# Will this change to a Trainium2 kernel pass its check?

The kernel runs 3 model parts in a row (falcon3, mt5d, qwen306) on the 8 cores of one Trainium2 chip. It is written with Tile and Bass and kept as a source tree under src/, which a build step joins into one file. The check builds it, runs it in the instruction-level simulator with the race detector on, and compares the outputs with a reference. The source before the change passes.

## The change

~~~diff
--- a/src/common/consts.py
+++ b/src/common/consts.py
@@ -30,8 +30,8 @@
         self.rows = take("rows", [R + 2, 256], BF16)
         self.cols = take("cols", [128, 4, R + 2], F32)
         self.table = k.nc.inline_tensor(per_core_table(), "t_core")
-        self.all = (self.gap, self.ident_f, self.ident, self.ones_f, self.ones, self.causal, self.turn, self.pair,
-                    self.key_at, self.eps, self.rows, self.cols)
+        self.first = (self.gap, self.ident_f, self.ident, self.ones_f, self.ones, self.causal, self.pair, self.key_at, self.eps)
+        self.second = (self.gap, self.ident_f, self.ident, self.ones_f, self.causal, self.turn, self.pair, self.rows, self.cols)
         self.at, at = {}, 0
         for name, n in ROWS:
             self.at[name] = (at, at + n)
--- a/src/common/exchange.py
+++ b/src/common/exchange.py
@@ -21,6 +21,14 @@
         self.send(dst, src, block, repeat=pattern)
     def scatter(self, dst, src, pattern, block=False):
         self.send(dst, src, block, rearrange=pattern)
+    def to_pair(self, dst, slot, src):
+        sem = self.free.pop(0)
+        for arm in self.tc.SwitchCoreId([mybir.EngineType.Pool], n=ARMS):
+            rank = arm.logical % 8
+            for target in (rank, rank ^ 1):
+                to = core_of(arm, target)
+                self.cc.remote_dma(slot(rank % 2), src, remote_sem=sem, pid=to.pnc, routing_id=to.rid, dma_engine_mask=route(arm, rank, target))
+            self.cc.wait_inc(sem, sum(route(arm, r, rank).bit_count() for r in (rank, rank ^ 1)), acquire=[dst])
     def to_first(self, dst, slot, src):
         sem = self.free.pop(0)
         for arm in self.tc.SwitchCoreId([mybir.EngineType.Pool], n=ARMS):
--- a/src/common/shards.py
+++ b/src/common/shards.py
@@ -1,10 +1,9 @@
 ALL = ("core_a", "core_b", "hbm")
-KV = ("core_a", "core_b")
 QUARTER = ("core_b", "hbm")
 HALF = ("core_a",)
 def spec():
     falcon3 = {
-        "falcon3_w_q": (None, ALL), "falcon3_w_k": (None, KV), "falcon3_w_v": (None, KV),
+        "falcon3_w_q": (None, ALL), "falcon3_w_k": (None, ALL), "falcon3_w_v": (None, ALL),
         "falcon3_w_o": (None, ALL), "falcon3_g_m": (ALL,),
         "falcon3_w_gate": (None, ALL), "falcon3_w_up": (None, ALL), "falcon3_w_down": (ALL, None),
     }
--- a/src/falcon3/attention.py
+++ b/src/falcon3/attention.py
@@ -34,7 +34,7 @@
     o = k.bank[4 + t]
     for d in range(2):
         for j in range(t + 1):
-            mm = k.pe.matmul(o[:, 128 * d:128 * d + 128], p.v[:, j, d::2], p.pT[t][:, j, :], start=j == 0, stop=j == t)
+            mm = k.pe.matmul(o[:, 128 * d:128 * d + 128], p.v[:, j, 128 * d:128 * d + 128], p.pT[t][:, j, :], start=j == 0, stop=j == t)
     k.A.wait(k.P.up(mm))
     return k.A.up(k.act.copy(p.mix[t][:], o[:, 0:256]))
 def start(k):
@@ -47,7 +47,7 @@
     k.section.finish(mixed(k, 0, p.rows[0]), p.mix[0])
     k.section.uses("P", p.p[0], p.pT[0])
     k.section.finish(p.rows[1], p.p[1])
-    k.section.uses("VA", *k.bank[0:3], k.bank[4], k.bank[6], k.bank[7])
+    k.section.uses("VA", *k.bank[0:3], k.bank[4])
 def second(k):
     p = k.f
     k.section.finish(mixed(k, 1, p.rows[1]), p.mix[1])
--- a/src/falcon3/front.py
+++ b/src/falcon3/front.py
@@ -56,57 +56,69 @@
         for t in range(2):
             last = k.dve.tensor_tensor(out[:, t::2], b[:, 256 * i + 128 * t:256 * i + 128 * t + 128], p.rbc[:, t::2], ALU.mult)
     p.turn_ready = k.V.up(last)
-def project(k, name, bank, h):
+def project_q(k, h):
     p = k.f
-    w = getattr(p, "w" + name)
-    k.P.wait(p.w_in[name][h])
+    k.P.wait(p.w_in["q"][h])
     for j in range(8 * h, 8 * h + 8):
-        k.P.wait(p.xT_in[j // 4])
         for m in range(2):
-            mm = k.pe.matmul(k.bank[bank][:, 256 * m:256 * m + 256], w[:, j, 128 * m:128 * m + 128], p.xT[:, j, :],
+            mm = k.pe.matmul(k.bank[4][:, 256 * m:256 * m + 256], p.wq[:, j, 128 * m:128 * m + 128], p.xT[:, j, :],
                              start=j == 0 and m == 0, stop=j == 15, skip_group_check=True)
     return k.P.up(mm)
-def project_v(k, h):
+def halves(k):
     p = k.f
-    k.P.wait(p.w_in["v"][h])
-    for j in range(8 * h, 8 * h + 8):
+    for j in range(16):
+        k.P.wait(p.w_in["k"][j // 8], p.xT_in[j // 4])
+        mm = k.pe.matmul(k.bank[5][:, 0:256], p.wk[:, j, :], p.xT[:, j, :], start=j == 0, stop=j == 15)
+    k.V.wait(k.P.up(mm))
+    k.section.finish(k.V.up(k.dve.tensor_copy(p.k_half[:], k.bank[5][:, 0:256])), p.k_half, k.bank[5])
+    for j in range(16):
+        k.P.wait(p.w_in["v"][j // 8])
         for t in range(2):
-            mm = k.pe.matmul(k.bank[6][:, 256 * t:256 * t + 256], p.xT[:, j, 128 * t:128 * t + 128], p.wv[:, j, :],
+            mm = k.pe.matmul(k.bank[6][:, 128 * t:128 * t + 128], p.xT[:, j, 128 * t:128 * t + 128], p.wv[:, j, :],
                              start=j == 0 and t == 0, stop=j == 15, skip_group_check=True)
-    return k.P.up(mm)
-def turn(k, bank, out, full):
+    k.A.wait(k.P.up(mm))
+    k.section.finish(k.A.up(k.act.copy(p.v_half[:], k.bank[6][:, 0:256])), p.v_half, k.bank[6])
+def send_halves(k):
     p = k.f
-    b = k.bank[bank][:].rearrange("p (h n) -> p h n", h=2)
+    for name in "kv":
+        dst, src = getattr(p, name + "_pair"), getattr(p, name + "_half")
+        k.x.to_pair(dst[:], lambda i: dst[:, i, :], src[:])
+def turn(k, src, out, full):
+    p = k.f
     k.V.wait(full, p.turn_ready)
-    k.dve.tensor_tensor(p.t1[:], b, p.cos[:].unsqueeze(1).to_broadcast([128, 2, 256]), ALU.mult)
-    both = k.V.up(k.dve.tensor_tensor(p.t2[:], b, p.sin[:].unsqueeze(1).to_broadcast([128, 2, 256]), ALU.mult))
+    k.dve.tensor_tensor(p.t1[:], src, p.cos[:].unsqueeze(1).to_broadcast([128, 2, 256]), ALU.mult)
+    both = k.V.up(k.dve.tensor_tensor(p.t2[:], src, p.sin[:].unsqueeze(1).to_broadcast([128, 2, 256]), ALU.mult))
     k.V.wait(both)
     k.dve.tensor_tensor(out[:, 0, :], p.t1[:, 0, :], p.t2[:, 1, :], ALU.subtract)
     done = k.V.up(k.dve.tensor_tensor(out[:, 1, :], p.t1[:, 1, :], p.t2[:, 0, :], ALU.add))
     k.V.wait(done)
     return done
-def run(k, between):
-    p = k.f
+def first(k):
+    p, s = k.f, k.section
     warm(k, 7, 5)
     transpose_x(k)
     token_factors(k)
-    project(k, "q", 4, 0)
-    project(k, "k", 5, 0)
-    q = project(k, "q", 4, 1)
+    halves(k)
+    s.uses("P", p.x_rows, p.wk, p.wv, p.xT)
+    s.uses("VA", p.x_rows, p.small, p.junk, *k.bank[0:4], k.bank[7])
+def second(k):
+    p, s = k.f, k.section
+    project_q(k, 0)
     turn_tables(k)
-    k.c.turn_cols(k, k.bank[0], p.xT_in[0])
-    kk = project(k, "k", 5, 1)
-    p.q_in = turn(k, 4, p.q, q)
-    p.k_in = turn(k, 5, p.k, kk)
-    project_v(k, 0)
-    between(k)
-    k.A.wait(project_v(k, 1))
+    k.c.turn_cols(k, k.bank[0], None)
+    q = project_q(k, 1)
+    p.q_in = turn(k, k.bank[4][:].rearrange("p (h n) -> p h n", h=2), p.q, q)
+    s.uses("P", p.xT, p.wq, p.diag, p.cos_rows, p.sin_rows)
+    s.uses("VA", p.small, p.rbc, p.t1, p.t2, p.cos, p.sin, p.q, k.bank[2], k.bank[3], k.bank[4], k.bank[7])
+def third(k):
+    p, s = k.f, k.section
+    p.k_in = turn(k, p.k_pair[:], p.k, None)
+    v = p.v_pair[:].rearrange("p d (t n) -> p t d n", t=2)
     for t in range(2):
-        v = k.act.activation(p.v[:, t, :], k.bank[6][:, 256 * t:256 * t + 256], ACT.Copy, scale=p.small[:, t:t + 1])
-    p.v_in = k.A.up(v)
-    s = k.section
-    s.finish(p.k_in, k.bank[5])
-    s.finish(p.v_in, p.v)
-    s.uses("P", p.x_rows, p.xT, p.wq, p.wk, p.wv, p.diag, p.cos_rows, p.sin_rows, p.q, p.k)
-    s.uses("VA", p.x_rows, p.small, p.rbc, p.t1, p.t2, p.cos, p.sin, p.junk)
+        last = k.act.activation(p.v[:, t, :].rearrange("p (d n) -> p d n", d=2), v[:, t], ACT.Copy, scale=p.small[:, t:t + 1])
+    p.v_in = k.A.up(last)
+    s.finish(p.v_in, p.v, p.v_pair)
+    s.uses("V", p.k_pair, p.t1, p.t2, p.cos, p.sin)
+    s.uses("P", p.k, p.q)
+    s.uses("VA", p.small)
 
--- a/src/falcon3/load.py
+++ b/src/falcon3/load.py
@@ -9,12 +9,11 @@
 def qkv(k):
     p = k.f
     p.w_in = {"q": [], "k": [], "v": []}
-    for names in ("qk", "v"):
+    for n in "kvq":
         for h in range(2):
-            for n in names:
-                w = getattr(p, "w" + n)
-                src = k.ins["falcon3_w_" + n].rearrange("(p kt) n -> p kt n", kt=16)
-                p.w_in[n].append(k.w.load(w, w[:, 8 * h:8 * h + 8, :], src[:, 8 * h:8 * h + 8, :]))
+            w = getattr(p, "w" + n)
+            src = k.ins["falcon3_w_" + n].rearrange("(p kt) n -> p kt n", kt=16)
+            p.w_in[n].append(k.w.load(w, w[:, 8 * h:8 * h + 8, :], src[:, 8 * h:8 * h + 8, :]))
 def gain(k):
     p, b = k.f, k.batch[0]
     b.load(p.gain_raw, p.gain_raw[:], k.ins["falcon3_g_a"].rearrange("(p kt) -> p kt", p=128))
@@ -27,8 +26,9 @@
         b.load(dst, dst[:], k.ins[name].rearrange("(p t) d -> p t d", t=2))
 def wo(k):
     w = k.f.wo
+    src = k.ins["falcon3_w_o"].rearrange("(k p) n -> p k n", p=128)
     for h in range(2):
-        k.w.load(w, *paired(k, w[:, 8 * h:8 * h + 8, :], "falcon3_w_o", 4 * h, 4 * h + 4))
+        k.w.load(w, w[:, 8 * h:8 * h + 8, :], src[:, 8 * h:8 * h + 8, :])
 def gate_up(k, group, which="gate up"):
     p = k.f
     for n in which.split():
--- a/src/falcon3/plan.py
+++ b/src/falcon3/plan.py
@@ -8,7 +8,7 @@
         A = a.region("A")
         self.x_rows = A.take("f_x_rows", [128, 2, 2048], BF16, EARLY)
         self.xT = A.take("f_xT", [128, 16, 256], BF16, EARLY)
-        self.wq, self.wk, self.wv = (A.take(f"f_w{n}", [128, 16, 256], BF16, EARLY) for n in "qkv")
+        self.wq, self.wk, self.wv = (A.take(f"f_w{n}", [128, 16, 256 if n == "q" else 128], BF16, EARLY) for n in "qkv")
         self.wo = A.take("f_wo", [128, 16, 256], BF16, (F_FRONT, F_WO2))
         B = a.region("B0"), a.region("B1")
         self.gate, self.up = ([r.take(f"f_{n}{g}", [128, 4, 1024], BF16, (F_FRONT, F_FFN)) for g in range(4)] for r, n in zip(B, ("gate", "up")))
@@ -18,6 +18,11 @@
         self.x1_all = [E.take(f"f_x1_all{t}", [128, 8, 256], BF16, (F_WO, F_FFN2)) for t in range(2)]
         self.x1_own = E.take("f_x1_own", [128, 8, 64], BF16, (F_WO2, M_SELF))
         self.ssq_all = E.take("f_ssq_all", [8, 256], F32, (F_WO, F_FFN))
+        P = a.region("E", 16, 2)
+        self.k_pair = P.take("f_k_pair", [128, 2, 256], BF16, EARLY)
+        self.v_pair = P.take("f_v_pair", [128, 2, 256], BF16, EARLY)
+        P = a.region("S", 17, 1)
+        self.k_half, self.v_half = (P.take(f"f_{n}_half", [128, 256], BF16, EARLY) for n in "kv")
         E = a.region("E", 0)
         self.part_in = [E.take(f"f_part_in{i}", [128, 8, n], BF16, (F_DOWN, M_SELF)) for i, n in enumerate((192, 320))]
         E = a.region("E", 8)
--- a/src/schedule.py
+++ b/src/schedule.py
@@ -25,11 +25,21 @@
         load.wo(k)
         load.gate_up(k, 0)
         k.c.make_rest(k)
-        front.run(k, attention.start)
+        front.first(k)
+        k.section.uses("PVAG", *k.c.first)
+    front.send_halves(k)
+    with Section(k):
+        front.second(k)
+        k.c.make_rest(k)
+        k.section.uses("PVA", *k.c.second)
+    with Section(k):
+        front.third(k)
+        attention.start(k)
         front.own_x(k)
         warm(k, 7, 2)
         attention.first(k)
-        k.section.uses("PVAG", *k.c.all)
+        k.section.uses("P", p.x_rows, k.c.ident)
+        k.section.uses("V", k.c.causal)
     attention.send(k, 0)
     with Section(k):
         attention.second(k)
@@ -173,8 +183,8 @@
     m.norm = Columns(k, 6, 32, 768, m.sq, m.hg, m.r)
     q.norm = Columns(k, 8, 16, 1024, q.sq, q.hg, q.r)
     k.turner = cache.Turner(k)
-    into = (*f.mix_all, *f.x1_all, f.ssq_all, f.x1_own, *f.part_in, m.k_all, *m.v_all, m.ck_all, m.cv_all, m.h_all, m.part_in, m.next_in, q.sum1, q.sum2)
-    k.x = Exchange(k, 22, [t[:] for t in into] + [t[:, :] for t in (k.y0_all, k.y1_all, k.tail_all)])
+    into = (f.k_pair, f.v_pair, *f.mix_all, *f.x1_all, f.ssq_all, f.x1_own, *f.part_in, m.k_all, *m.v_all, m.ck_all, m.cv_all, m.h_all, m.part_in, m.next_in, q.sum1, q.sum2)
+    k.x = Exchange(k, 24, [t[:] for t in into] + [t[:, :] for t in (k.y0_all, k.y1_all, k.tail_all)])
     with tc.manual_schedule():
         falcon3(k)
         mt5d(k)
~~~

## Review

The change splits the Falcon3 front into three sections and adds a pairwise exchange of key and value halves. How does src/schedule.py before the change order the sections?

~~~text
$ cat -n src/schedule.py | sed -n '1,70p'
1	from src.common.consts import Consts
2	from src.common.exchange import Exchange
3	from src.common.kernel import Kernel
4	from src.common.lines import Section
5	from src.common.norms import Columns
6	from src.common.warm import warm
7	from src.falcon3 import attention, down, ffn, front, load, plan, reduce, wo
8	from src.mt5d import attention as m_attention, cross, ffn as m_ffn, load as m_load, memory, out, plan as m_plan, qkv, reduce as m_reduce
9	from src.qwen306 import attention as q_attention, cache, ffn as q_ffn, load as q_load, plan as q_plan, qkv as q_qkv
10	LN_EXP, SILU, GELU = "natural_log_exp_and_others", "silu_and_others", "gelu_apprx_tanh_and_others"
11	def tables(k, name):
12	    k.act.preload_act_table_set(name)
13	def falcon3(k):
14	    p = k.f
15	    with Section(k):
16	        tables(k, LN_EXP)
17	        k.rank = k.pe.partition_id()
18	        load.x(k)
19	        k.c.make(k)
20	        load.gain(k)
21	        load.turn_rows(k)
22	        k.c.load(k)
23	        k.c.load_core(k)
24	        load.qkv(k)
25	        load.wo(k)
26	        load.gate_up(k, 0)
27	        k.c.make_rest(k)
28	        front.run(k, attention.start)
29	        front.own_x(k)
30	        warm(k, 7, 2)
31	        attention.first(k)
32	        k.section.uses("PVAG", *k.c.all)
33	    attention.send(k, 0)
34	    with Section(k):
35	        attention.second(k)
36	    attention.send(k, 1)
37	    with Section(k):
38	        warm(k, 4, 14)
39	    for t in range(2):
40	        with Section(k):
41	            if t == 0:
42	                k.w.hold_sent(p.mix[1])
43	                load.gate_up(k, 1, "gate")
44	            wo.run(k, t)
45	        wo.send(k, t)
46	    with Section(k):
47	        wo.squares(k)
48	        wo.residual(k)
49	        k.w.hold(warm(k, 4, 23))
50	        load.gate_up(k, 1, "up")
51	    wo.send_squares(k)
52	    wo.send_residual(k)
53	    with Section(k):
54	        ffn.start(k, 0)
55	    with Section(k):
56	        ffn.start(k, 1)
57	        k.w.depth = 6
58	        for group in (2, 3):
59	            load.gate_up(k, group)
60	        load.down(k)
61	        m_load.first(k, "kvq")
62	        m_load.memory(k)
63	        m_load.second(k)
64	        ffn.finish(k, lambda: tables(k, SILU))
65	        down.first(k)
66	        down.product(k, (4, 5))
67	    down.send(k, 0)
68	def mt5d(k):
69	    p = k.m
70	    with Section(k):
~~~

Lines 27 to 32 of src/schedule.py show one section holding make_rest, front.run and one uses call. The change keeps make_rest in the first section and adds a second in the middle. What does src/common/consts.py write, and on which engines?

~~~text
$ cat -n src/common/consts.py | sed -n '1,80p'
1	import numpy as np
2	from src.common.arena import BF16, F32
3	from src.common.kernel import ALU, ds
4	from src.common.stages import END, F_FRONT
5	NEG = -1.0e30
6	LIFE = (F_FRONT, END)
7	EPS = 1.0e-6
8	ROWS = (("falcon3_g_m", 1), ("mt5d_g_a", 3), ("mt5d_g_c", 3), ("mt5d_g_m", 3), ("qwen306_g_a", 4), ("qwen306_g_m", 4))
9	R = 18
10	def per_core_table():
11	    t = np.zeros((8, 128, 2), np.float32)
12	    for c in range(8):
13	        t[c, :, 0] = 24 * c + np.arange(128) % 32
14	        t[c, :, 1] = float(c == 0)
15	    return t
16	class Consts:
17	    def __init__(self, k):
18	        region = k.arena.region("K")
19	        take = lambda name, shape, dtype: region.take("c_" + name, shape, dtype, LIFE)
20	        self.gap = take("gap", [128, 128], F32)
21	        self.ident_f, self.ident = take("ident_f", [128, 128], F32), take("ident", [128, 128], BF16)
22	        self.ones_f, self.ones = take("ones_f", [128, 128], F32), take("ones", [128, 128], BF16)
23	        self.causal = take("causal", [128, 256], F32)
24	        self.turn = take("turn", [128, 128], F32)
25	        self.pair = take("pair", [128, 16], F32)
26	        self.zero = take("zero", [128, 512], BF16)
27	        self.core = take("core", [128, 2], F32)
28	        self.key_at = take("key_at", [128, 192], F32)
29	        self.eps = take("eps", [128, 1], F32)
30	        self.rows = take("rows", [R + 2, 256], BF16)
31	        self.cols = take("cols", [128, 4, R + 2], F32)
32	        self.table = k.nc.inline_tensor(per_core_table(), "t_core")
33	        self.all = (self.gap, self.ident_f, self.ident, self.ones_f, self.ones, self.causal, self.turn, self.pair,
34	                    self.key_at, self.eps, self.rows, self.cols)
35	        self.at, at = {}, 0
36	        for name, n in ROWS:
37	            self.at[name] = (at, at + n)
38	            at += n
39	    def col(self, name):
40	        lo, hi = self.at[name]
41	        return self.cols[:, 0:2, lo:hi].rearrange("p m r -> p r m")
42	    def head(self, i, j):
43	        return self.cols[:, 2 + j, R + i:R + i + 1]
44	    def load(self, k):
45	        b, ins = k.batch[1], k.ins
46	        for name, n in ROWS:
47	            lo, hi = self.at[name]
48	            b.load(self.rows, self.rows[lo:hi, :], ins[name].rearrange("(r n) -> r n", r=n))
49	        for j, (gain, part) in enumerate((("qwen306_g_qn", "qwen306_cos"), ("qwen306_g_kn", "qwen306_sin"))):
50	            b.load(self.rows, self.rows[R:R + 1, 128 * j:128 * j + 128], ins[gain].rearrange("(r n) -> r n", r=1))
51	            for h in (0, 64):
52	                b.load(self.rows, self.rows[R + 1:R + 2, 128 * j + h:128 * j + h + 64], ins[part][:, :])
53	        self.rows_in = b.close()
54	    def load_core(self, k):
55	        b = k.batch[2]
56	        b.load(self.core, self.core[:], self.table[ds(k.pool.partition_id(), 1), :, :].rearrange("c p n -> (c p) n"))
57	        self.core_in = b.close()
58	    def make(self, k):
59	        line, g, v = k.G, k.pool, k.dve
60	        gap = line.up(g.iota(self.gap[:], [[1, 128]], base=0, channel_multiplier=-1, allow_small_or_imprecise_dtypes=True))
61	        k.V.wait(gap)
62	        v.tensor_scalar(self.ident[:], self.gap[:], 0.0, None, ALU.is_equal)
63	        self.ident_in = k.V.up(v.tensor_scalar(self.ident_f[:], self.gap[:], 0.0, None, ALU.is_equal))
64	        self.zero_in = line.up(g.memset(self.zero[:], 0.0))
65	        g.memset(self.ones_f[:], 1.0)
66	        g.memset(self.ones[:], 1.0)
67	        self.ones_in = line.up(g.memset(self.eps[:], EPS))
68	        g.memset(self.causal[:, 0:128], 0.0)
69	        self.iotas = line.up(g.iota(self.key_at[:], [[1, 192]], base=0, channel_multiplier=0, allow_small_or_imprecise_dtypes=True))
70	        for q in range(4):
71	            rows = self.pair[32 * q:32 * q + 32, :]
72	            k.G.wait(self.iotas)
73	            self.iotas = line.up(g.iota(rows, [[-2, 16]], base=8 * q, channel_multiplier=1, allow_small_or_imprecise_dtypes=True))
74	    def turn_cols(self, k, bank, free):
75	        k.P.wait(self.rows_in, self.ident_in, free)
76	        b, n = bank.bitcast(BF16), R + 2
77	        views = (self.rows[:, 0::2], self.rows[:, 1::2], self.rows[:, 0:128], self.rows[:, 128:256])
78	        for i, view in enumerate(views):
79	            full = k.pe.transpose(b[:, n * i:n * i + n], view, self.ident[0:n, 0:n])
80	        k.V.wait(k.P.up(full))
~~~

Lines 58 to 80 show make on Pool and Vector, and turn_cols waiting on rows_in and ident_in with free now None; make_rest lies below line 80. What does make_rest write?

~~~text
$ cat -n src/common/consts.py | sed -n '78,94p'
78	        for i, view in enumerate(views):
79	            full = k.pe.transpose(b[:, n * i:n * i + n], view, self.ident[0:n, 0:n])
80	        k.V.wait(k.P.up(full))
81	        self.cols_in = k.V.up(k.dve.tensor_copy(self.cols[:], b[:, 0:4 * n].rearrange("p (i n) -> p i n", i=4)))
82	        k.section.uses("V", bank)
83	    def make_rest(self, k):
84	        v = k.dve
85	        k.V.wait(self.iotas)
86	        v.tensor_scalar(self.causal[:, 128:256], self.gap[:], 0.0, NEG, ALU.is_gt, ALU.mult)
87	        minus = k.V.up(v.tensor_scalar(self.turn[:], self.gap[:], -64.0, -1.0, ALU.is_equal, ALU.mult))
88	        k.V.wait(minus)
89	        v.scalar_tensor_tensor(self.turn[:], self.gap[:], 64.0, self.turn[:], ALU.is_equal, ALU.add)
90	        square = k.V.up(v.tensor_scalar(self.pair[:], self.pair[:], -0.5, None, ALU.add))
91	        k.V.wait(square)
92	        square = k.V.up(v.tensor_tensor(self.pair[:], self.pair[:], self.pair[:], ALU.mult))
93	        k.V.wait(square)
94	        self.rest_in = k.V.up(v.tensor_scalar(self.pair[:], self.pair[:], 0.3, NEG, ALU.is_gt, ALU.mult))
~~~

make_rest writes causal, turn and pair on Vector after iotas; pair at lines 90 to 94 is updated in place, so its second run squares masks holding NEG, -1.0e30, beyond F32 range. Open hazards: pair becoming infinite in a second make_rest, bytes under k_pair and k_half, exchange counts. Does the simulator check values for finiteness?

~~~text
$ grep -rnE 'isfinite|isinf|require_finite|nan_check|non.?finite|check_nan|nonfinite' lib/concourse
(library or docs, not printed)
~~~

The library does have a finiteness switch: bass_interp.py line 5033 and bass2jax.py line 3060 default it to on. How does the constructor in bass_interp.py, line 5033 and on, describe the finiteness switch?

~~~text
$ cat -n lib/concourse/bass_interp.py | sed -n '5025,5085p'
(library or docs, not printed)
~~~

Line 5033 shows finiteness required by default, with a remark that it is disabled for testing overflows, so an infinite pair is a likely stop. Next the new bytes: who else is alive in regions E and S in src/falcon3/plan.py?

~~~text
$ cat -n src/falcon3/plan.py | sed -n '1,54p'
1	from src.common.arena import BF16, F32
2	from src.common.stages import F_ATT, F_DOWN, F_DOWN2, F_FFN, F_FFN2, F_FRONT, F_WO, F_WO2, M_QKV, M_SELF
3	EARLY = (F_FRONT, F_FRONT)
4	class Plan:
5	    def __init__(self, a):
6	        self.tile_in = {}
7	        self.ffn_in = {}
8	        A = a.region("A")
9	        self.x_rows = A.take("f_x_rows", [128, 2, 2048], BF16, EARLY)
10	        self.xT = A.take("f_xT", [128, 16, 256], BF16, EARLY)
11	        self.wq, self.wk, self.wv = (A.take(f"f_w{n}", [128, 16, 256], BF16, EARLY) for n in "qkv")
12	        self.wo = A.take("f_wo", [128, 16, 256], BF16, (F_FRONT, F_WO2))
13	        B = a.region("B0"), a.region("B1")
14	        self.gate, self.up = ([r.take(f"f_{n}{g}", [128, 4, 1024], BF16, (F_FRONT, F_FFN)) for g in range(4)] for r, n in zip(B, ("gate", "up")))
15	        self.down = a.region("C").take("f_down", [128, 8, 2048], BF16, (F_FRONT, M_QKV))
16	        E = a.region("E")
17	        self.mix_all = [E.take(f"f_mix_all{t}", [128, 8, 256], BF16, (F_ATT, F_WO2)) for t in range(2)]
18	        self.x1_all = [E.take(f"f_x1_all{t}", [128, 8, 256], BF16, (F_WO, F_FFN2)) for t in range(2)]
19	        self.x1_own = E.take("f_x1_own", [128, 8, 64], BF16, (F_WO2, M_SELF))
20	        self.ssq_all = E.take("f_ssq_all", [8, 256], F32, (F_WO, F_FFN))
21	        E = a.region("E", 0)
22	        self.part_in = [E.take(f"f_part_in{i}", [128, 8, n], BF16, (F_DOWN, M_SELF)) for i, n in enumerate((192, 320))]
23	        E = a.region("E", 8)
24	        self.part = [E.take(f"f_part{i}", [128, 8, n], BF16, (F_DOWN, M_SELF)) for i, n in enumerate((192, 320))]
25	        self.junk = a.region("E", 8).take("f_junk", [128, 2048], BF16, EARLY)
26	        S = a.region("S", 0, 8)
27	        self.q, self.k, self.v = (S.take(f"f_{n}", [128, 2, 256], BF16, (F_FRONT, F_ATT)) for n in "qkv")
28	        self.mix = [S.take(f"f_mix{t}", [128, 256], BF16, (F_ATT, F_WO2)) for t in range(2)]
29	        self.x_ownT = S.take("f_x_ownT", [128, 2, 256], BF16, (F_FRONT, F_WO2))
30	        self.rbc = S.take("f_rbc", [128, 256], F32, (F_FRONT, F_FFN2))
31	        self.small = S.take("f_small", [128, 16], F32, (F_FRONT, F_FFN))
32	        F = a.region("S", 8, 9)
33	        self.t1, self.t2 = (F.take(f"f_t{i}", [128, 2, 256], F32, EARLY) for i in (1, 2))
34	        self.cos, self.sin = (F.take(f"f_{n}", [128, 256], F32, EARLY) for n in ("cos", "sin"))
35	        self.cos_rows, self.sin_rows = (F.take(f"f_{n}_rows", [128, 2, 128], BF16, EARLY) for n in ("cos", "sin"))
36	        self.diag = F.take("f_diag", [128, 2, 128], F32, EARLY)
37	        self.gain, self.gain_raw = F.take("f_gain", [128, 16], F32, EARLY), F.take("f_gain_raw", [128, 16], BF16, EARLY)
38	        W = a.region("S", 8, 8)
39	        self.x1f = [W.take(f"f_x1f{t}", [128, 2, 128], F32, (F_WO, F_FFN)) for t in range(2)]
40	        self.x1g = [W.take(f"f_x1g{t}", [128, 256], BF16, (F_WO, F_FFN)) for t in range(2)]
41	        self.sq = [W.take(f"f_sq{t}", [128, 256], BF16, (F_WO, F_WO2)) for t in range(2)]
42	        self.x1b = W.take("f_x1b", [128, 8, 64], BF16, (F_WO, F_FFN))
43	        self.ssq = W.take("f_ssq", [1, 256], F32, (F_WO, F_FFN))
44	        self.diag2 = W.take("f_diag2", [128, 2, 128], F32, (F_WO, F_FFN))
45	        T = a.region("S", 17, 4)
46	        self.s = [T.take(f"f_s{t}", [128, 256], F32, (F_ATT, F_ATT)) for t in range(2)]
47	        self.p = [T.take(f"f_p{t}", [128, 256], BF16, (F_ATT, F_ATT)) for t in range(2)]
48	        self.pT = [T.take(f"f_pT{t}", [128, 2, 128], BF16, (F_ATT, F_ATT)) for t in range(2)]
49	        self.hid = a.region("S", 0).take("f_hid", [128, 8, 256], BF16, (F_FFN, M_QKV))
50	        self.act = [a.region("S", 4 + 3 * t).take(f"f_act{t}", [128, 256], F32, (F_FFN, F_FFN2)) for t in range(2)]
51	        self.glu = [a.region("S", 16 + 2 * t).take(f"f_glu{t}", [128, 2, 256], F32, (F_FFN, F_FFN2)) for t in range(2)]
52	        Y = a.region("S", 8, 5)
53	        self.y0T = Y.take("f_y0T", [128, 16, 32], BF16, (F_DOWN, M_SELF))
54	        self.y0r = Y.take("f_y0r", [32, 2048], BF16, (F_DOWN, M_SELF))
~~~

The plan lines place k_pair and k_half by region and offset. How does src/common/arena.py turn region, offset, size and lifetime into bytes, and does it check overlaps?

~~~text
$ cat -n src/common/arena.py | sed -n '1,39p'
1	from concourse import mybir
2	KIB = 1024
3	REGIONS = {"K": 7, "A": 48, "B0": 32, "B1": 32, "C": 32, "D": 15, "E": 18, "S": 21, "X": 2.5}
4	F32, BF16 = mybir.dt.float32, mybir.dt.bfloat16
5	SIZE = {F32: 4, BF16: 2}
6	def row_bytes(shape, dtype):
7	    size = SIZE[dtype]
8	    for n in shape[1:]:
9	        size *= n
10	    return size
11	class Arena:
12	    def __init__(self, nc):
13	        self.nc, self.total = nc, int(sum(REGIONS.values()) * KIB)
14	        self.base = -(-nc._sbuf_addr_for_side(None) // 32) * 32
15	        self.slab = nc.alloc_sbuf_tensor("slab", [128, self.total], mybir.dt.uint8)
16	        self.taken = []
17	        self.bank = [nc.alloc_psum_tensor(f"bank{i}", [128, 512], F32) for i in range(8)]
18	    def place(self, name, shape, dtype, at, live):
19	        end = at + row_bytes(shape, dtype)
20	        assert at % 32 == 0 and end <= self.total, (name, at, end)
21	        for other, lo, hi, span in self.taken:
22	            apart = at >= hi or end <= lo or live[0] > span[1] or span[0] > live[1]
23	            assert apart, f"{name} {at}..{end} {live} meets {other} {lo}..{hi} {span}"
24	        self.taken.append((name, at, end, live))
25	        return self.nc.alloc_sbuf_tensor_at(name, list(shape), dtype, offset=self.base + at)
26	    def region(self, name, at=0.0, size=None):
27	        names = list(REGIONS)
28	        start = int(sum(REGIONS[n] for n in names[:names.index(name)]) * KIB)
29	        end = start + int(REGIONS[name] * KIB)
30	        at = start + int(at * KIB)
31	        return Region(self, at, end if size is None else at + int(size * KIB))
32	class Region:
33	    def __init__(self, arena, at, end):
34	        self.arena, self.at, self.end = arena, at, end
35	    def take(self, name, shape, dtype, live):
36	        t = self.arena.place(name, shape, dtype, self.at, live)
37	        self.at += -(-row_bytes(shape, dtype) // 32) * 32
38	        assert self.at <= self.end, f"{name}: region over by {self.at - self.end}"
39	        return t
~~~

Regions E at 16 and S at 17 KiB hold k_pair and k_half within F_FRONT, and place asserts overlaps by lifetime; S 17 is reused by f_s0 in F_ATT. How does src/common/exchange.py allocate semaphores, acquire destinations and count arrivals, so that to_pair can be compared with to_first and send?

~~~text
$ cat -n src/common/exchange.py | sed -n '1,33p'
1	from concourse import mybir
2	from concourse.libnrt import ArmIdentity, get_dma_mask_from_physical
3	ARMS = 128
4	def core_of(arm, rank):
5	    first = int(arm) - int(arm) % 8
6	    chip = [ArmIdentity(first + q, n=ARMS) for q in range(8)]
7	    return next(a.pa for a in chip if a.logical % 8 == rank)
8	def route(arm, source, target):
9	    return get_dma_mask_from_physical(core_of(arm, source).phys, core_of(arm, target).phys)
10	class Exchange:
11	    def __init__(self, k, sems, shared):
12	        self.tc = k.tc
13	        self.block = k.tc.collective(replica_groups=[list(range(8))], sems=sems, shared_outs=shared)
14	        self.cc = self.block.__enter__()
15	        self.free = list(self.cc.sems)
16	    def send(self, dst, src, block, **pattern):
17	        sem = self.free.pop(0)
18	        inc = self.cc.remote_dma_broadcast_einops(dst, src, remote_sem=sem, **pattern)
19	        self.cc.wait_inc(sem, inc, acquire=[dst], block_collective=block)
20	    def gather(self, dst, src, pattern, block=False):
21	        self.send(dst, src, block, repeat=pattern)
22	    def scatter(self, dst, src, pattern, block=False):
23	        self.send(dst, src, block, rearrange=pattern)
24	    def to_first(self, dst, slot, src):
25	        sem = self.free.pop(0)
26	        for arm in self.tc.SwitchCoreId([mybir.EngineType.Pool], n=ARMS):
27	            rank, target = arm.logical % 8, core_of(arm, 0)
28	            self.cc.remote_dma(slot(rank), src, remote_sem=sem, pid=target.pnc, routing_id=target.rid,
29	                               dma_engine_mask=route(arm, rank, 0))
30	            if rank == 0:
31	                self.cc.wait_inc(sem, sum(route(arm, r, 0).bit_count() for r in range(8)), acquire=[dst])
32	    def close(self):
33	        self.block.__exit__(None, None, None)
~~~

In exchange.py to_first sums the mask bits of eight sources, on rank 0 alone; to_pair sums those of two, on every rank. Where does the library state its finite check?

~~~text
$ grep -rnE 'finite.{0,80}(output|result|written|write|raise|check)|(output|result|written|write|raise|check).{0,80}finite|require_nnan' lib/concourse
(library or docs, not printed)
~~~

The hits in bass_interp_rust.pyi include line 170, on NonfiniteError, and line 1202: with ignore_data_errors off, maybe_assert_finite raises it for a NaN under require_nnan and for any value not finite under require_finite. What reaches that check is still not shown. Next, does wo layout match: what does load.py's paired mapping place in each row?

~~~text
$ cat -n src/falcon3/load.py | sed -n '1,39p'
1	def x(k):
2	    p = k.f
3	    src = k.ins["falcon3_x"].rearrange("(t p) d -> p t d", p=128)
4	    p.x_in = [k.w.load(p.x_rows, p.x_rows[:, t, :], src[:, t, :]) for t in range(2)]
5	def paired(k, tensor, name, lo, hi):
6	    src = k.ins[name].rearrange("(c p m) n -> p c (m n)", p=128, m=2)
7	    dst = tensor.rearrange("p (c m) n -> p c (m n)", m=2)
8	    return dst, src[:, lo:hi]
9	def qkv(k):
10	    p = k.f
11	    p.w_in = {"q": [], "k": [], "v": []}
12	    for names in ("qk", "v"):
13	        for h in range(2):
14	            for n in names:
15	                w = getattr(p, "w" + n)
16	                src = k.ins["falcon3_w_" + n].rearrange("(p kt) n -> p kt n", kt=16)
17	                p.w_in[n].append(k.w.load(w, w[:, 8 * h:8 * h + 8, :], src[:, 8 * h:8 * h + 8, :]))
18	def gain(k):
19	    p, b = k.f, k.batch[0]
20	    b.load(p.gain_raw, p.gain_raw[:], k.ins["falcon3_g_a"].rearrange("(p kt) -> p kt", p=128))
21	    k.V.wait(b.close())
22	    p.gain_in = k.V.up(k.dve.tensor_copy(p.gain[:], p.gain_raw[:]))
23	    k.section.uses("VA", p.gain, p.gain_raw)
24	def turn_rows(k):
25	    p, b = k.f, k.batch[1]
26	    for dst, name in ((p.cos_rows, "falcon3_cos"), (p.sin_rows, "falcon3_sin")):
27	        b.load(dst, dst[:], k.ins[name].rearrange("(p t) d -> p t d", t=2))
28	def wo(k):
29	    w = k.f.wo
30	    for h in range(2):
31	        k.w.load(w, *paired(k, w[:, 8 * h:8 * h + 8, :], "falcon3_w_o", 4 * h, 4 * h + 4))
32	def gate_up(k, group, which="gate up"):
33	    p = k.f
34	    for n in which.split():
35	        w = getattr(p, n)[group]
36	        p.ffn_in.setdefault(group, []).append(k.w.load(w, *paired(k, w[:], "falcon3_w_" + n, 2 * group, 2 * group + 2)))
37	def down(k):
38	    src = k.ins["falcon3_w_down"].rearrange("(k p) n -> p k n", p=128)
39	    k.f.down_in = [k.w.load(k.f.down, k.f.down[:, j, :], src[:, j, :]) for j in range(8)]
~~~

load.py lines 5 to 8 put row 256c+2p+m at wo chunk 2c+m, so contiguous wo matches contiguous v. The transfer's source k_half is overwritten later by f_s0 at S 17 KiB; what does lib/concourse/tile.py say of remote_dma sources?

~~~text
$ grep -rnE 'def remote_dma|local_sem|first send|reads? (its|the) source|source.*(overwrit|reus|still)|in every arm|wait_inc\(' lib/concourse/tile.py
(library or docs, not printed)
~~~

In lib/concourse/tile.py, lines 1108 to 1123 say that a remote_dma given no local_sem gets a semaphore from Tile that releases its source, and lines 632 to 681 hold the rules. What do lines 625 to 670 require of sends?

~~~text
$ cat -n lib/concourse/tile.py | sed -n '618,672p'
(library or docs, not printed)
~~~

Without local_sem Tile gives the send a completion semaphore that releases its source, which covers k_half, and to_pair passes none. Still unseen: the Rust code applying the finite check, kernel.py and wo.py. Does the changed kernel stop at the second make_rest's square of pair?

## Verdict

1. The change splits the front into three sections, exchanges k and v halves, and runs make_rest twice: it stays after gate_up and is added after front.second.
2. Memory: k_pair and v_pair fill E 16 to 18 KiB, k_half and v_half S 17 to 18 KiB. arena.py lines 21 to 23 assert overlaps by lifetime; f_s0 and x1_own live later. A remote_dma given no local_sem has its source released by a semaphore from Tile (tile.py lines 1121 to 1123).
3. Counts: to_pair sums masks of both sources on a fresh semaphore, as two sends of one mask each arrive; slots grow by two. The mesh rank order is unread, likely fine.
4. Layout: v is now contiguous, and wo rows 128k+p replace 256c+2p+m; the two agree. wo.py is unread.
5. Heaviest: pair is updated in place (consts.py lines 90 to 94). iota leaves values other than 0 and 1, so run one writes NEG, -1.0e30. Run two squares it at line 92: 1e60 exceeds F32 and becomes inf. Line 94 would restore NEG, so the final mask is right, but require_finite defaults to True (bass_interp.py line 5033), with a NonfiniteError. The check on this inf is likely, its Rust code unread. Before, make_rest ran once and stayed finite.

Forecast: NaN or inf.

## The check

~~~text
tile_stack_falcon3_mt5d_qwen306.py: 41 modules, 1788 lines
E   concourse.bass_interp.WorkerFailure: Worker process crashed during simulation: 1 (exit code 1), 2 (exit code 1), 3 (exit code 1), 4 (exit code 1), 5 (exit code 1), 6 (exit code 1), 7 (exit code 1), 8 (exit code 1)
E   Worker 1 raised bass_rust.NonfiniteError: timed_kernel/c_pair_101 has 1968 nonfinite elements, 96.09375%
E   caused by RuntimeError: in instruction I-1363: OpDebugInfo(OpDebugInfoData { op_name: None, tensorizer_id: None, filename: Some("tile_stack_falcon3_mt5d_qwen306.py"), lineno: Some(254), bass_funcname: Some("common_consts__Consts.make_rest"), kernel_name: Some("test_tile_stack_falcon3_mt5d_qwen306:timed_kernel"), 
E   (The other workers' errors are in this exception's `raised`, and on stderr.)
1 failed
~~~

## Finding the cause

The run stopped with NonfiniteError on c_pair in make_rest, 1968 elements: the second run does overflow. Which lines of the changed src/schedule.py hold the two make_rest calls and the tiles that each section lists?

~~~text
$ cat -n src/schedule.py | sed -n '13,52p'
13	def falcon3(k):
14	    p = k.f
15	    with Section(k):
16	        tables(k, LN_EXP)
17	        k.rank = k.pe.partition_id()
18	        load.x(k)
19	        k.c.make(k)
20	        load.gain(k)
21	        load.turn_rows(k)
22	        k.c.load(k)
23	        k.c.load_core(k)
24	        load.qkv(k)
25	        load.wo(k)
26	        load.gate_up(k, 0)
27	        k.c.make_rest(k)
28	        front.first(k)
29	        k.section.uses("PVAG", *k.c.first)
30	    front.send_halves(k)
31	    with Section(k):
32	        front.second(k)
33	        k.c.make_rest(k)
34	        k.section.uses("PVA", *k.c.second)
35	    with Section(k):
36	        front.third(k)
37	        attention.start(k)
38	        front.own_x(k)
39	        warm(k, 7, 2)
40	        attention.first(k)
41	        k.section.uses("P", p.x_rows, k.c.ident)
42	        k.section.uses("V", k.c.causal)
43	    attention.send(k, 0)
44	    with Section(k):
45	        attention.second(k)
46	    attention.send(k, 1)
47	    with Section(k):
48	        warm(k, 4, 14)
49	    for t in range(2):
50	        with Section(k):
51	            if t == 0:
52	                k.w.hold_sent(p.mix[1])
~~~

src/schedule.py calls make_rest at lines 27 and 33; the first section's list omits turn while the second's holds it, so the list fits a single call at line 33. Is the kernel right once the call at line 27 is gone?

The message names c_pair with 1968 nonfinite elements, 96.09375% of its 128 by 16 values, in make_rest. make_rest in src/common/consts.py updates pair in place at lines 90 to 94. The first call, src/schedule.py line 27, turns each distance into 0 or NEG, -1.0e30. The second call, line 33, subtracts 0.5 and squares at line 92, so each NEG becomes 1e60, beyond F32, and the simulator refuses the inf. The change added line 33 and left line 27 standing. The lists show that the call belongs to the second section: consts.py's first omits turn, second holds it. The patch removes line 27, so pair is squared once, after the sends of the halves.

~~~diff
--- a/src/schedule.py
+++ b/src/schedule.py
@@ -24,7 +24,6 @@
         load.qkv(k)
         load.wo(k)
         load.gate_up(k, 0)
-        k.c.make_rest(k)
         front.first(k)
         k.section.uses("PVAG", *k.c.first)
     front.send_halves(k)
~~~

The kernel likely passes: pair stays finite, turn and causal are written in the second section ahead of their readers, and Tile orders the Pool writes of the first section before it. A second fault hidden behind the early stop remains possible, since wo.py and the mesh order are unread.

~~~text
tile_stack_falcon3_mt5d_qwen306.py: 41 modules, 1787 lines
Relative error of output 0 in the simulator: 4.798e-03
Relative error of output 1 in the simulator: 7.654e-03
Relative error of output 2 in the simulator: 7.536e-03
1 passed
~~~

## Why

In src/common/consts.py, make_rest updates the tile pair in place at lines 90 to 94: subtract 0.5, square, compare with 0.3, multiply by NEG, which is -1.0e30. The first call turns pair into zeros and NEG. The change kept that call in the first section of src/schedule.py, line 27, and added a second in the next section, line 33; squaring NEG at line 92 gives 1e60, beyond F32. The run stopped with NonfiniteError in make_rest, naming c_pair with 1968 nonfinite elements. With line 27 removed and nothing else altered, the check passed; the runs do not try removing line 33 instead. To carry away: in these runs, pair's in-place update stayed finite when it ran once on the iota values and overflowed when it ran again on its own result.

Read before the verdict: src/schedule.py:1-70, src/common/consts.py:1-80, src/common/consts.py:78-94, lib/concourse/bass_interp.py:5025-5085, src/falcon3/plan.py:1-54, src/common/arena.py:1-39, src/common/exchange.py:1-33, src/falcon3/load.py:1-39, lib/concourse/tile.py:618-672.
